# Will this change to a Trainium2 kernel pass its check?

The kernel runs 3 model parts in a row (whispe, codegen350, persimmon) on the 8 cores of one Trainium2 chip. It is written with Tile and Bass and kept as a source tree under src/, which a build step joins into one file. The check builds it, runs it in the instruction-level simulator with the race detector on, and compares the outputs with a reference. The source before the change passes.

## The change

~~~diff
--- a/src/codegen350/attend.py
+++ b/src/codegen350/attend.py
@@ -1,6 +1,8 @@
 from src.codegen350.config import SCALE, TOKENS
 from src.common import heads
 SHAPE = heads.Shape("codegen350", TOKENS, True, SCALE, scores=(0, 1), keys=(2, 3), mixed=4, row=5)
+RINGS = (("codegen350.scores", SHAPE.scores), ("codegen350.keys", SHAPE.keys))
+POOLS = ("scores", "keys")
 def block(kit, j):
     def put(j, turned):
         kit.nc.scalar.copy(kit.live.mix[:, j, :], turned[:].rearrange("p t q -> p (t q)"))
--- a/src/codegen350/down.py
+++ b/src/codegen350/down.py
@@ -1,4 +1,4 @@
-from src.codegen350.attend import SHAPE
+from src.codegen350.attend import POOLS, RINGS
 from src.codegen350.config import BLOCKS, HT
 from src.common.dims import COLS, KT, P, WIDTH
 from src.common.planner import ACT, DVE, NET, PE, Op, act, dve, net, pe
@@ -14,7 +14,7 @@
         w_o = kit.stream.get("codegen350.qkvo")[:, 3 * KT * P : 4 * KT * P]
         down = kit.stream.get("codegen350.down").rearrange("p (k c) -> p k c", c=WIDTH)
         rows, cols = slice(t * P, (t + 1) * P), slice(n * COLS, (n + 1) * COLS)
-        ps = self.ps[t, n] = kit.ps(*(("codegen350.keys", SHAPE.keys) if n else ("codegen350.scores", SHAPE.scores)), (P, COLS))
+        ps = self.ps[t, n] = kit.ps(*RINGS[n], (P, COLS))
         for m in range(HT):
             kit.nc.tensor.matmul(ps[:], lhsT=live.hid[:, m, self.j, rows], rhs=down[:, m, cols], start=m == 0, stop=False)
         kit.nc.tensor.matmul(ps[:], lhsT=live.mix[:, self.j, rows], rhs=w_o[:, cols], start=False, stop=True)
@@ -27,7 +27,7 @@
         out, puts = [], []
         for t in range(2):
             for n in range(WIDTH // COLS):
-                mm = Op(PE, pe(*[COLS] * (HT + 1)), lambda t=t, n=n: self.matmuls(t, n), list(needs), rank, patience, "keys" if n else "scores")
+                mm = Op(PE, pe(*[COLS] * (HT + 1)), lambda t=t, n=n: self.matmuls(t, n), list(needs), rank, patience, POOLS[n])
                 puts.append(Op(ACT if n else DVE, act(COLS) if n else dve(COLS), lambda t=t, n=n: self.put(t, n), [mm], rank, frees=[mm]))
                 out.append(mm)
         self.sent = Op(NET, net(1.0), self.send, list(puts), rank)
--- a/src/codegen350/enter.py
+++ b/src/codegen350/enter.py
@@ -1,4 +1,4 @@
-from src.codegen350.attend import SHAPE
+from src.codegen350.attend import POOLS, RINGS
 from src.codegen350.config import ROWS, TILES, TOKENS
 from src.common.dims import ACTF, ALU, BF16, COLS, HALF, KT, P
 from src.common.norms import Norm
@@ -24,7 +24,7 @@
         self.h = kit.live.h = kit.sb("codegen350.h")
     def flip(self, b):
         kit = self.kit
-        self.ps[b] = kit.ps(*(("codegen350.keys", SHAPE.keys) if b % 2 else ("codegen350.scores", SHAPE.scores)), (P, 2, TOKENS), dtype=BF16)
+        self.ps[b] = kit.ps(*RINGS[b % 2], (P, 2, TOKENS), dtype=BF16)
         for k in (2 * b, 2 * b + 1):
             for t in range(TILES):
                 mm = kit.nc.tensor.transpose(self.ps[b][:, k % 2, t * P : (t + 1) * P], kit.live.rows2[:, t, k * P : (k + 1) * P], kit.consts.eye)
@@ -40,7 +40,7 @@
     def ops(self, rank):
         out, self.puts = [], []
         for b in range(PAIRS):
-            flip = Op(PE, pe(*[P] * (2 * TILES)), lambda b=b: self.flip(b), [], rank, pool="keys" if b % 2 else "scores")
+            flip = Op(PE, pe(*[P] * (2 * TILES)), lambda b=b: self.flip(b), [], rank, pool=POOLS[b % 2])
             out.append(flip)
             for k in (2 * b, 2 * b + 1):
                 cost = act(TOKENS) if k % 2 else dve(TOKENS)
--- a/src/codegen350/finish.py
+++ b/src/codegen350/finish.py
@@ -1,19 +1,15 @@
 from src.codegen350.config import ROWS, TILES
 from src.common.dims import COLS, CORES, HALF, OWN, P, WIDTH
 from src.whispe.config import ROWS as Y0
-BANKS = (4, 5)
-def run(kit, j):
+def run(kit, j, n, ring):
     nc, live = kit.nc, kit.live
-    rows = slice(j * OWN, (j + 1) * OWN)
-    live.sum = []
-    for n in range(WIDTH // COLS):
-        cols = slice(n * COLS, (n + 1) * COLS)
-        ps = kit.ps("codegen350.sum", [BANKS[n]], (ROWS, COLS))
-        nc.tensor.matmul(ps[rows, :], lhsT=kit.consts.pick3[: Y0 + 1, rows], rhs=live.y0[: Y0 + 1, cols], start=True, stop=False)
-        for t in range(2):
-            fold = kit.consts.fold[:, t * OWN : (t + 1) * OWN]
-            nc.tensor.matmul(ps[rows, :], lhsT=fold, rhs=live.got[j][:, t, cols], start=False, stop=t == 1)
-        live.sum.append(ps)
+    rows, cols = slice(j * OWN, (j + 1) * OWN), slice(n * COLS, (n + 1) * COLS)
+    ps = kit.ps(*ring, (ROWS, COLS))
+    nc.tensor.matmul(ps[rows, :], lhsT=kit.consts.pick3[: Y0 + 1, rows], rhs=live.y0[: Y0 + 1, cols], start=True, stop=False)
+    for t in range(2):
+        fold = kit.consts.fold[:, t * OWN : (t + 1) * OWN]
+        live.gate3 = nc.tensor.matmul(ps[rows, :], lhsT=fold, rhs=live.got[j][:, t, cols], start=False, stop=t == 1)
+    live.sum[n] = ps
 def keep(kit, j, n):
     rows, cols = slice(j * OWN, (j + 1) * OWN), slice(n * COLS, (n + 1) * COLS)
     (kit.nc.vector.tensor_copy if n else kit.nc.scalar.copy)(kit.live.y1[rows, cols], kit.live.sum[n][rows, :])
--- a/src/codegen350/flow.py
+++ b/src/codegen350/flow.py
@@ -10,32 +10,38 @@
 from src.common.planner import SP, Op
 from src.persimmon import enter as enter3
 from src.persimmon.merge import Merge
+from src.whispe import finish as finish1
 WEIGHTS = 25.0
 def run(kit):
     kit.arena.stage("codegen350.run")
-    with Channel(kit, buffers(kit) + enter3.buffers(kit), 3) as channel:
+    with Channel(kit, finish1.buffers(kit) + buffers(kit) + enter3.buffers(kit), 4) as channel:
         planner.emit(ops(kit, channel), {**attend.SHAPE.pools()})
 def ops(kit, channel):
     live = kit.live
     live.hid, live.mix = kit.sb("codegen350.hid"), kit.sb("codegen350.mix")
     turn = Turn(kit)
     out = turn.ops(0)
-    gate = Op(SP, 0.0, lambda: kit.stream.pump(8, gate=live.gate2), out[:1])
+    def behind():
+        kit.stream.pump(4, gate=live.gate2)
+        finish1.send(kit, channel, live.gate2)
+        finish1.store(kit)
+    gate = Op(SP, 0.0, behind, out[:1])
     span = lambda j: (j * BLOCK, BLOCK)
     keys, first = qkv.Turned(kit, attend.SHAPE, qkv.K, 0, TOKENS), qkv.Turned(kit, attend.SHAPE, qkv.Q, *span(FIRST))
     last, values = qkv.Turned(kit, attend.SHAPE, qkv.Q, *span(LAST)), qkv.Values(kit, attend.SHAPE, qkv.V, 0, TOKENS)
-    out += [gate] + keys.ops(0, turn.puts) + first.ops(1, turn.puts) + values.ops(4, turn.puts) + last.ops(6, turn.puts)
+    out += [gate] + keys.ops(0, turn.puts) + first.ops(1, turn.puts) + values.ops(4, turn.puts) + last.ops(20, turn.puts)
     one, zero = attend.block(kit, FIRST), attend.block(kit, LAST)
+    ups = [Up(kit, FIRST), Up(kit, LAST)]
+    downs = [Down(kit, j, channel) for j in (FIRST, LAST)]
+    enter = enter3.Enter(kit, channel)
     out += one.ops(2, [values.last], keys.puts + first.puts)
-    out += zero.ops(8, [values.last], keys.puts + last.puts)
-    ups = [Up(kit, FIRST), Up(kit, LAST)]
-    out += ups[0].ops(9, 0.0, None, one.exps + zero.exps, turn.puts)
-    downs = [Down(kit, j, channel) for j in (FIRST, LAST)]
+    out += ups[0].ops(9, 0.0, None, one.exps, turn.puts)
     out += downs[0].ops(11, 0.0, ups[0].gelus + [one.last])
-    out += ups[1].ops(20, 0.25, ups[0], (), ())
-    enter = enter3.Enter(kit, channel)
     out += enter.ops(12, downs[0].sent)
-    out += downs[1].ops(22, 0.25, ups[1].gelus + [zero.last])
+    out += zero.ops(20, [values.last], keys.puts + last.puts, ups[0].gelus)
+    out += ups[1].ops(24, 0.1, ups[0], zero.exps, ())
+    out += downs[1].ops(26, 0.1, ups[1].gelus + [zero.last])
+    out.append(Op(SP, 0.0, lambda: kit.stream.pump(4, gate=live.gate3), enter.totals))
     out += Merge(kit).ops(18, WEIGHTS, [enter.sent])
     return out
 
--- a/src/codegen350/up.py
+++ b/src/codegen350/up.py
@@ -1,8 +1,7 @@
 from src.codegen350.config import HIDDEN, HT
 from src.common.dims import ACTF, BLOCK, KT, P
-from src.common.planner import ACT, PE, Op, act, pe
+from src.common.planner import ACT, PE, TABLE, Op, act, pe
 BANKS = (6, 7)
-TABLE = 1.3
 class Up:
     def __init__(self, kit, j):
         self.kit, self.j, self.ps = kit, j, {}
--- a/src/common/heads.py
+++ b/src/common/heads.py
@@ -1,6 +1,6 @@
 from dataclasses import dataclass
 from src.common.dims import ALU, BF16, BLOCK, COLS, HEAD, P
-from src.common.planner import ACT, DVE, NET, PE, Op, act, dve, pe
+from src.common.planner import ACT, DVE, NET, PE, TABLE, Op, act, dve, pe
 from src.common.softmax import EXTRA, divide, exp, max_to_row, row_max
 PITCH = HEAD + 2
 STEPS = BLOCK // P
@@ -106,11 +106,15 @@
         self.turned = self.kit.ps(self.a.name + ".keys", self.a.keys, (P, STEPS, P), dtype=BF16)
         for i in range(STEPS):
             self.kit.nc.tensor.transpose(self.turned[:, i, :], self.rows[:, i, :], self.kit.consts.eye)
-    def ops(self, rank, values=(), queries=()):
+    def ops(self, rank, values=(), queries=(), table=()):
         out, sums = [], []
         self.exps = []
         for h, u in enumerate(self.units):
             mine, ex = u.ops(rank + h, queries)
+            if table and h == 0:
+                ex[0].cost += TABLE
+            for op in ex:
+                op.after += list(table)
             self.exps += ex
             n = sum(self.a.seen(STEPS * self.j + i) // P for i in range(STEPS))
             first = [sums[0]] if h else []
--- a/src/common/planner.py
+++ b/src/common/planner.py
@@ -2,6 +2,7 @@
 from dataclasses import dataclass, field
 PE, ACT, DVE, POOL, SP, NET = "PE", "ACT", "DVE", "POOL", "SP", "NET"
 HOP = 0.08
+TABLE = 1.3
 def pe(*columns):
     return sum(n / 1950 + 0.01 for n in columns)
 def act(n, count=1):
--- a/src/common/softmax.py
+++ b/src/common/softmax.py
@@ -12,7 +12,7 @@
     nc = kit.nc
     nc.vector.reciprocal(rec[:], total)
     nc.vector.tensor_tensor(out, mixed, rec[:].to_broadcast(list(mixed.shape)), ALU.mult)
-def prepare(kit, name, memset, other=None):
+def operands(kit, name, memset):
     live = kit.live
     live.q = [kit.sb(f"{name}.q{h}") for h in range(2)]
     live.k = [kit.sb(f"{name}.k{h}") for h in range(2)]
@@ -20,7 +20,8 @@
     for t in (live.q, live.k):
         memset(t[0][HEAD:P, :], 0.0)
         memset(t[1][0:HEAD, :], 0.0)
+def ones(kit, memset):
     for h, at in enumerate(EXTRA):
-        (other or memset)(live.k[h][at : at + 1, :], 1.0)
-    (other or memset)(live.v[:, :, :, HEAD : HEAD + 1], 1.0)
+        memset(kit.live.k[h][at : at + 1, :], 1.0)
+    memset(kit.live.v[:, :, :, HEAD : HEAD + 1], 1.0)
 
--- a/src/persimmon/enter.py
+++ b/src/persimmon/enter.py
@@ -1,4 +1,5 @@
 from src.codegen350 import finish as finish2
+from src.codegen350.attend import POOLS, RINGS
 from src.codegen350.flow_dims import FIRST
 from src.common.dims import BF16, BLOCK, COLS, KT, OWN, P, WIDTH
 from src.common.norms import Norm
@@ -22,14 +23,15 @@
         self.kit.nc.gpsimd.tensor_copy(y1[LO:HI, WIDTH:IN], y1[LO:HI, :WIDTH])
     def ops(self, rank, got):
         norm, n = self.norm, self.n
-        total = Op(PE, pe(*[COLS] * 6), lambda: finish2.run(self.kit, FIRST), [got], rank)
-        stats = Op(DVE, 1.5, lambda: norm.stats([self.part(0), self.part(1)]), [total], rank)
+        self.kit.live.sum = {}
+        totals = self.totals = [Op(PE, pe(*[COLS] * 3), lambda i=i: finish2.run(self.kit, FIRST, i, RINGS[i]), [got], rank, pool=POOLS[i]) for i in range(2)]
+        stats = Op(DVE, 1.5, lambda: norm.stats([self.part(0), self.part(1)]), totals, rank)
         root = Op(POOL, 0.75, norm.root, [stats], rank)
         centers = [Op(DVE, dve(COLS), lambda: norm.center(n[LO:HI, :COLS], self.part(0)), [root], rank)]
         centers.append(Op(ACT, act(COLS), lambda: norm.center_act(n[LO:HI, COLS:], self.part(1)), [root], rank))
         self.sent = Op(NET, net(0.5), self.send, centers, rank)
-        keeps = [Op(DVE if i else ACT, dve(COLS) if i else act(COLS), lambda i=i: finish2.keep(self.kit, FIRST, i), centers, rank + 5) for i in range(2)]
-        return [total, stats, root, *centers, self.sent, *keeps, Op(POOL, 1.1, self.double, keeps, rank + 5)]
+        keeps = [Op(DVE if i else ACT, dve(COLS) if i else act(COLS), lambda i=i: finish2.keep(self.kit, FIRST, i), centers, rank + 1, frees=[totals[i]]) for i in range(2)]
+        return [*totals, stats, root, *centers, self.sent, *keeps, Op(POOL, 1.1, self.double, keeps, rank + 5)]
 def turn(kit):
     nc, live = kit.nc, kit.live
     live.ng = kit.sb("persimmon.h")
--- a/src/persimmon/flow.py
+++ b/src/persimmon/flow.py
@@ -5,31 +5,37 @@
 from src.common.exchange import Channel
 from src.persimmon import down, enter, finish, up
 from src.persimmon.config import HT, IN
-from src.whispe import finish as finish1
-LAST_WAIT = 10
+LAST_WAIT = 8
+EARLY = 3
+SUMS = (4, 5)
+LAG = 2
 def run(kit):
     kit.arena.stage("persimmon.up")
     chunks = IN // COLS
-    outs = finish1.buffers(kit) + finish2.buffers(kit) + finish.buffers(kit)
-    with Channel(kit, outs, 2 * chunks + 2) as channel:
+    outs = finish2.buffers(kit) + finish.buffers(kit)
+    with Channel(kit, outs, 2 * chunks + 1) as channel:
         enter.turn(kit)
         for m in range(HT):
             up.run(kit, m)
-            if m == 0:
-                finish1.send(kit, channel, kit.live.gate3)
-                finish1.store(kit)
-        finish2.run(kit, LAST)
-        for n in range(2):
-            finish2.keep(kit, LAST, n)
-        finish2.send(kit, channel)
-        finish2.store(kit)
+            if m == EARLY:
+                output2(kit, channel)
         kit.arena.stage("persimmon.down")
         for n in range(chunks):
             down.run(kit, n, channel)
-            if n:
-                finish.run(kit, n - 1)
-                finish.store(kit, n - 1, channel)
-        warm.matmuls(kit, 1, LAST_WAIT)
-        finish.run(kit, chunks - 1)
-        finish.store(kit, chunks - 1, channel)
+            if n >= LAG:
+                close(kit, n - LAG, channel)
+        for n in range(chunks - LAG, chunks):
+            if n == chunks - 1:
+                warm.matmuls(kit, 1, LAST_WAIT)
+            close(kit, n, channel)
+def output2(kit, channel):
+    for n in range(2):
+        finish2.run(kit, LAST, n, ("codegen350.sum", SUMS))
+    for n in range(2):
+        finish2.keep(kit, LAST, n)
+    finish2.send(kit, channel)
+    finish2.store(kit)
+def close(kit, n, channel):
+    finish.run(kit, n)
+    finish.store(kit, n, channel)
 
--- a/src/persimmon/up.py
+++ b/src/persimmon/up.py
@@ -6,9 +6,7 @@
         live.hid3 = kit.sb("persimmon.hid")
     ps = kit.ps("persimmon.up", BANKS, (P, BLOCK))
     for k in range(KT):
-        mm = nc.tensor.matmul(ps[:], lhsT=live.w[:, k, m * P : (m + 1) * P], rhs=live.ng[:, k, :], start=k == 0, stop=k == KT - 1)
-        if m == k == 0:
-            live.gate3 = mm
+        nc.tensor.matmul(ps[:], lhsT=live.w[:, k, m * P : (m + 1) * P], rhs=live.ng[:, k, :], start=k == 0, stop=k == KT - 1)
     r = kit.sb("persimmon.r")
     nc.scalar.activation(r[:], ps[:], ACTF.Relu, bias=live.bias[:, m : m + 1])
     nc.vector.tensor_tensor(live.hid3[:, m, :], r[:], r[:], ALU.mult)
--- a/src/schedule.py
+++ b/src/schedule.py
@@ -16,7 +16,7 @@
     *vecs.bufs("vecs2", FIRST, LAST),
     Buf("warm.act", (P, 1), F32, FIRST, LAST),
     Buf("y0", (config.ROWS + 1, WIDTH), BF16, FIRST, LAST),
-    Buf("y0all", (config.ROWS, CORES, WIDTH), BF16, plan3.UP, LAST),
+    Buf("y0all", (config.ROWS, CORES, WIDTH), BF16, plan2.RUN, plan2.RUN),
     Buf("y1", (config2.ROWS + 1, config3.IN), BF16, FIRST, LAST),
     Buf("y1all", (config2.ROWS, CORES, WIDTH), BF16, plan3.UP, LAST),
 ]
--- a/src/whispe/begin.py
+++ b/src/whispe/begin.py
@@ -20,9 +20,8 @@
     out_proj.load(kit)
     kit.stream.pump(AHEAD - 4)
 def run(kit, first, channel):
-    softmax.prepare(kit, "whispe", kit.nc.vector.memset, kit.nc.gpsimd.memset)
+    softmax.operands(kit, "whispe", kit.nc.vector.memset)
     ops = [Op(PE, 0.4, lambda: first.turn(0), ready=5.5, rank=1.5)]
-    ops += [Op(POOL, 1.1, lambda t=t: out_proj.own_rows(kit, t), rank=30, patience=1.0, ready=18.0) for t in range(TILES)]
     queries, keys, values = [], [], []
     for j in range(BLOCKS):
         block = norm_a.Block(kit, j)
@@ -32,5 +31,11 @@
         queries.append(q[1:])
         keys += k[1:]
         values += v
+        roots = block.roots
+    ones = Op(POOL, 1.6, lambda: softmax.ones(kit, kit.nc.gpsimd.memset), list(roots), 25)
+    ops.append(ones)
+    for t in range(TILES):
+        ops.append(Op(POOL, 1.1 if t else 6.0, lambda t=t: out_proj.own_rows(kit, t), [ones], 30))
+    keys.append(ones)
     planner.emit(ops + attend.ops(kit, channel, queries, keys, values), attend.SHAPE.pools())
 
--- a/src/whispe/flow.py
+++ b/src/whispe/flow.py
@@ -23,7 +23,8 @@
     out_proj.keep(kit)
 def mlp(kit):
     kit.arena.stage("whispe.ffn")
-    softmax.prepare(kit, "codegen350", kit.nc.gpsimd.memset)
+    softmax.operands(kit, "codegen350", kit.nc.gpsimd.memset)
+    softmax.ones(kit, kit.nc.gpsimd.memset)
     with Channel(kit, enter2.buffers(kit), 1) as channel:
         ffn.run(kit)
         kit.stream.pump(3)
--- a/src/whispe/norm_a.py
+++ b/src/whispe/norm_a.py
@@ -34,6 +34,7 @@
             out, center = [last], Op(DVE, 0.5, lambda: norm.center(n, x), [], rank)
         root = Op(POOL, 0.75, norm.root, [last], rank)
         center.after = [root]
+        self.root = root
         self.flipped = Op(PE, 0.9, self.flip, [center], rank)
         return out + [root, center, self.flipped]
 class Block:
@@ -54,6 +55,7 @@
     def ops(self, needs):
         out = [op for t in self.tiles for op in t.ops()]
         flips = [t.flipped for t in self.tiles]
+        self.roots = [t.root for t in self.tiles]
         self.puts = [Op(DVE if k // 4 else ACT, dve(BLOCK) if k // 4 else act(BLOCK), lambda k=k: self.put(k), flips + needs, PER * self.j + 1) for k in range(KT)]
         return out + self.puts
 
--- a/src/whispe/out_proj.py
+++ b/src/whispe/out_proj.py
@@ -8,13 +8,14 @@
     live = kit.live
     live.xo, live.hi, live.lo = kit.sb("whispe.xo"), kit.sb("whispe.hi"), kit.sb("whispe.lo")
     live.y0, live.y1 = kit.sb("y0"), kit.sb("y1")
-    live.pid = kit.nc.gpsimd.partition_id()
-    kit.nc.gpsimd.memset(live.y1[0:OWN, WIDTH:], 0.0)
 def load(kit):
     live, sync = kit.live, kit.nc.sync
+    kit.nc.vector.memset(live.y1[0:OWN, WIDTH:], 0.0)
     for tile, at, name in ((live.xo, ROWS, "whispe_b_o"), (live.hi, ROWS, "whispe_b_down"), (live.y0, ROWS, "codegen350_b_down"), (live.y1, 2 * OWN, "persimmon_b_down")):
         kit.stream.fetch(tile, [(tile[at : at + 1, :], kit.ins[name].rearrange("(o c) -> o c", o=1))], sync)
 def own_rows(kit, t):
+    if t == 0:
+        kit.live.pid = kit.nc.gpsimd.partition_id()
     rows = kit.ins["whispe_x"][bass.ds(kit.live.pid * HALF + t * P, HALF), :]
     kit.nc.gpsimd.dma_start(out=kit.live.xo[t * HALF : (t + 1) * HALF, :], in_=rows)
 def residual(kit):
~~~

## Review

The diff moves the FIRST block's output-1 sums from banks 4 and 5 into the scores and keys rings with pool names and a frees list; the LAST block's sums stay on banks 4 and 5 (SUMS). Which of PE order, pool slots and frees does src/common/planner.py, imported by the changed src/common/heads.py, actually enforce, and how does an emitted order follow from rank, ready, after and patience?

~~~text
$ cat -n src/common/planner.py | sed -n '1,80p'
1	from collections import defaultdict
2	from dataclasses import dataclass, field
3	PE, ACT, DVE, POOL, SP, NET = "PE", "ACT", "DVE", "POOL", "SP", "NET"
4	HOP = 0.08
5	def pe(*columns):
6	    return sum(n / 1950 + 0.01 for n in columns)
7	def act(n, count=1):
8	    return count * (0.2 + n * 0.00083)
9	def dve(n, count=1):
10	    return count * (0.08 + n * 0.00104)
11	def net(megabytes):
12	    return 3.5 + 3 * megabytes
13	@dataclass(eq=False)
14	class Op:
15	    engine: str
16	    cost: float
17	    emit: object
18	    after: list = field(default_factory=list)
19	    rank: float = 0.0
20	    patience: float = 0.0
21	    pool: str = None
22	    frees: list = field(default_factory=list)
23	    ready: float = 0.0
24	def order(ops, pools):
25	    end, busy, takes, freed_by = {}, defaultdict(float), defaultdict(list), {}
26	    for op in ops:
27	        for taker in op.frees:
28	            freed_by[taker] = op
29	    left, out = list(ops), []
30	    def start(op):
31	        if any(a not in end for a in op.after):
32	            return None
33	        at = max([busy[op.engine], op.ready] + [end[a] + (HOP if a.engine != op.engine else 0.0) for a in op.after])
34	        if op.pool and len(takes[op.pool]) >= pools[op.pool]:
35	            last = freed_by[takes[op.pool][-pools[op.pool]]]
36	            if last not in end:
37	                return None
38	            at = max(at, end[last] + HOP)
39	        return at
40	    while left:
41	        starts = [(at + op.patience, op.rank, at, i) for i, op in enumerate(left) if (at := start(op)) is not None]
42	        assert starts, "the stage's work waits for itself"
43	        _, _, at, i = min(starts)
44	        op = left.pop(i)
45	        end[op] = busy[op.engine] = at + op.cost
46	        if op.pool:
47	            takes[op.pool].append(op)
48	        out.append((at, op))
49	    out.sort(key=lambda x: x[0])
50	    return out, max(end.values())
51	def emit(ops, pools):
52	    ordered, length = order(ops, pools)
53	    for _, op in ordered:
54	        op.emit()
55	    print("PLAN", len(ops), round(length, 1), [round(at, 1) for at, op in ordered if op.engine == NET])
56	    return length
~~~

The planner simulates starts, takes a slot when its pool's older taker has been freed in the plan, asserts on stalls, and emits by planned start; hardware waits are left to other code. Following the changed import in src/common/heads.py: which banks and pool counts do the units use?

~~~text
$ cat -n src/common/heads.py | sed -n '1,80p'
1	from dataclasses import dataclass
2	from src.common.dims import ALU, BF16, BLOCK, COLS, HEAD, P
3	from src.common.planner import ACT, DVE, NET, PE, Op, act, dve, pe
4	from src.common.softmax import EXTRA, divide, exp, max_to_row, row_max
5	PITCH = HEAD + 2
6	STEPS = BLOCK // P
7	@dataclass(frozen=True)
8	class Shape:
9	    name: str
10	    tokens: int
11	    causal: bool
12	    scale: float
13	    scores: tuple
14	    keys: tuple
15	    mixed: int
16	    row: int
17	    def seen(self, t):
18	        return (t + 1) * P if self.causal else self.tokens
19	    def chunks(self, j):
20	        n = [self.seen(STEPS * j + i) for i in range(STEPS)]
21	        out = [[(i, 0, min(COLS, n[i]))] for i in range(STEPS)]
22	        rest = [(i, COLS, n[i] - COLS) for i in range(STEPS) if n[i] > COLS]
23	        return out + ([rest] if rest else [])
24	    def pools(self):
25	        return {"scores": len(self.scores), "keys": len(self.keys), "row": 1, "mixed": 1}
26	class Unit:
27	    def __init__(self, kit, a, j, h):
28	        self.kit, self.a, self.j, self.h = kit, a, j, h
29	        self.neg, self.ps, self.tiles = kit.sb(a.name + ".neg"), {}, {}
30	        self.chunks = a.chunks(j)
31	        split = len(self.chunks) > STEPS
32	        self.part = [kit.sb(a.name + ".max") for _ in range(2)] if split else [self.neg]
33	        self.pairs = a.seen(STEPS * j + 1) // (2 * P)
34	    def score(self, c):
35	        kit, a, nc, live = self.kit, self.a, self.kit.nc, self.kit.live
36	        ps = self.ps[c] = kit.ps(a.name + ".scores", a.scores, (P, COLS))
37	        for at, (i, first, n) in enumerate(self.chunks[c]):
38	            t = STEPS * self.j + i
39	            out, lhs = ps[:, at * n : (at + 1) * n], live.q[self.h][:, t * P : (t + 1) * P]
40	            nc.tensor.matmul(out, lhsT=lhs, rhs=live.k[self.h][:, first : first + n], start=True, stop=not a.causal, skip_group_check=True)
41	            if a.causal:
42	                nc.tensor.matmul(out[:, n - P :], lhsT=kit.consts.eye, rhs=kit.consts.mask, start=False, stop=True, skip_group_check=True)
43	    def max(self, c):
44	        i, _, n = self.chunks[c][0]
45	        m = len(self.chunks[c])
46	        row_max(self.kit, self.part[c // STEPS][:, i : i + m], self.ps[c][:, : m * n].rearrange("p (m n) -> p m n", m=m))
47	    def combine(self):
48	        self.kit.nc.vector.tensor_tensor(self.neg[:], self.part[0][:], self.part[1][:], ALU.min)
49	    def row(self):
50	        at = EXTRA[self.h]
51	        self.ps["row"] = self.kit.ps(self.a.name + ".row", [self.a.row], (P, BLOCK))
52	        for i in range(STEPS):
53	            max_to_row(self.kit, self.ps["row"][at : at + 1, i * P : (i + 1) * P], self.neg[:, i : i + 1], self.kit.consts.eye)
54	    def copy(self):
55	        at, j = EXTRA[self.h], self.j
56	        self.kit.nc.scalar.copy(self.kit.live.q[self.h][at : at + 1, j * BLOCK : (j + 1) * BLOCK], self.ps["row"][at : at + 1, :])
57	    def keys(self, pair):
58	        kit, a, j, nc, live = self.kit, self.a, self.j, self.kit.nc, self.kit.live
59	        ps = self.ps["keys", pair] = kit.ps(a.name + ".keys", a.keys, (P, 2, BLOCK))
60	        edge = a.causal and pair == j
61	        for i in range(2):
62	            t, c = 2 * pair + i, i * P if edge else 0
63	            rhs = live.q[self.h][:, j * BLOCK + c : (j + 1) * BLOCK]
64	            nc.tensor.matmul(ps[:, i, c:], lhsT=live.k[self.h][:, t * P : (t + 1) * P], rhs=rhs, start=True, stop=not edge, skip_group_check=True)
65	            if edge:
66	                nc.tensor.matmul(ps[:, i, c : c + P], lhsT=kit.consts.mask, rhs=kit.consts.eye, start=False, stop=True, skip_group_check=True)
67	    def exp(self, pair):
68	        kit, a, ps = self.kit, self.a, self.ps["keys", pair]
69	        p = self.tiles[pair] = kit.sb(a.name + ".p")
70	        if a.causal and pair == self.j:
71	            for i in range(2):
72	                exp(kit, p[:, i, i * P :], ps[:, i, i * P :], a.scale)
73	        else:
74	            exp(kit, p[:], ps[:], a.scale)
75	    def sums(self, block):
76	        a, h = self.a, self.h
77	        for i in range(STEPS):
78	            n = a.seen(STEPS * self.j + i) // P
79	            for t in range(n):
80	                lhs, rhs = self.tiles[t // 2][:, t % 2, i * P : (i + 1) * P], self.kit.live.v[:, t, h, : HEAD + 1]
~~~

The same file continues below line 80, where the changed hunk of the attention block lies. Which op takes and frees the keys slot for the turned tile, and which banks hold the mixed and row tiles?

~~~text
$ cat -n src/common/heads.py | sed -n '80,145p'
80	                lhs, rhs = self.tiles[t // 2][:, t % 2, i * P : (i + 1) * P], self.kit.live.v[:, t, h, : HEAD + 1]
81	                self.kit.nc.tensor.matmul(block.mixed[:, i, h, : HEAD + 1], lhsT=lhs, rhs=rhs, start=t == 0, stop=t == n - 1)
82	    def ops(self, rank, needs):
83	        cols = [sum(n for _, _, n in c) for c in self.chunks]
84	        score = [Op(PE, pe(n), lambda c=c: self.score(c), list(needs), rank, pool="scores") for c, n in enumerate(cols)]
85	        top = [Op(DVE, dve(n), lambda c=c: self.max(c), [score[c]], rank, frees=[score[c]]) for c, n in enumerate(cols)]
86	        if len(self.part) > 1:
87	            top.append(Op(DVE, 0.15, self.combine, list(top), rank))
88	        row = Op(PE, pe(P, P), self.row, list(top), rank, pool="row")
89	        copy = Op(ACT, act(BLOCK), self.copy, [row], rank, frees=[row])
90	        keys = [Op(PE, pe(BLOCK, BLOCK), lambda p=p: self.keys(p), [copy], rank, pool="keys") for p in range(self.pairs)]
91	        ex = [Op(ACT, act(2 * BLOCK), lambda p=p: self.exp(p), [keys[p]], rank, frees=[keys[p]]) for p in range(self.pairs)]
92	        return score + top + [row, copy] + keys + ex, ex
93	class Block:
94	    def __init__(self, kit, a, j, send=None, put=None):
95	        self.kit, self.a, self.j, self.send, self.put = kit, a, j, send, put
96	        self.units = [Unit(kit, a, j, h) for h in range(2)]
97	    def open(self):
98	        self.mixed, self.rows = self.kit.ps(self.a.name + ".mixed", [self.a.mixed], (P, STEPS, 2, PITCH)), self.kit.sb(self.a.name + ".rows")
99	        self.units[0].sums(self)
100	    def divide(self):
101	        groups = lambda ap: ap.rearrange("p i h e -> p (i h) e")
102	        mixed = self.mixed[:]
103	        out = self.rows[:].rearrange("p i (h e) -> p (i h) e", h=2)
104	        divide(self.kit, out, groups(mixed[:, :, :, :HEAD]), groups(mixed[:, :, :, HEAD : HEAD + 1]), self.kit.sb(self.a.name + ".rec"))
105	    def turn(self):
106	        self.turned = self.kit.ps(self.a.name + ".keys", self.a.keys, (P, STEPS, P), dtype=BF16)
107	        for i in range(STEPS):
108	            self.kit.nc.tensor.transpose(self.turned[:, i, :], self.rows[:, i, :], self.kit.consts.eye)
109	    def ops(self, rank, values=(), queries=()):
110	        out, sums = [], []
111	        self.exps = []
112	        for h, u in enumerate(self.units):
113	            mine, ex = u.ops(rank + h, queries)
114	            self.exps += ex
115	            n = sum(self.a.seen(STEPS * self.j + i) // P for i in range(STEPS))
116	            first = [sums[0]] if h else []
117	            sums.append(Op(PE, n * 0.035, (lambda: self.units[1].sums(self)) if h else self.open, ex + list(values) + first, rank + h, pool=None if h else "mixed"))
118	            out += mine + [sums[-1]]
119	        div = Op(DVE, 0.6, self.divide, list(sums), rank + 1, frees=[sums[0]])
120	        if self.send:
121	            self.last = Op(NET, 0.0, lambda: self.send(self.j, self.rows), [div], rank + 1)
122	            return out + [div, self.last]
123	        turn = Op(PE, pe(P, P), self.turn, [div], rank + 1, pool="keys")
124	        self.last = Op(ACT, act(BLOCK), lambda: self.put(self.j, self.turned), [turn], rank + 1, frees=[turn])
125	        return out + [div, turn, self.last]
~~~

Slots are taken by scores, keys, row and mixed ops and freed by exp, max, copy, divide and the final copy; mixed is bank 4 and row bank 5 in codegen350, also the new SUMS banks. Where are kit.ps, the arena stage, pump and fetch, gate2, gate3, y0all, the Channel, and every BANKS or kit.ps use defined?

~~~text
$ grep -rnE 'def (ps|sb|stage|pump|fetch|get|take|release)\b|kit\.ps\(|BANKS? =|gate2|gate3|y0all|Channel\(|class (Channel|Stream|Arena|Kit)' src
src/schedule.py:19:    Buf("y0all", (config.ROWS, CORES, WIDTH), BF16, plan3.UP, LAST),
src/common/flip.py:6:        ps = kit.ps(name, [b], (P, half, n), dtype=BF16)
src/common/warm.py:3:    ps = kit.ps("warm", [bank], (P, COLS))
src/common/kit.py:4:class Kit:
src/common/kit.py:10:    def sb(self, name):
src/common/kit.py:12:    def ps(self, name, banks, shape, **kw):
src/common/arena.py:36:class Arena:
src/common/arena.py:49:    def stage(self, name):
src/common/arena.py:52:    def take(self, name):
src/common/dims.py:12:BANK = 2048
src/common/vecs.py:21:        ps = self.kit.ps("vecs.turn", [bank], (P, P), dtype=BF16)
src/common/stream.py:16:class Stream:
src/common/stream.py:20:    def fetch(self, tile, pairs, queue, gate=None):
src/common/stream.py:28:    def pump(self, count, gate=None):
src/common/stream.py:45:    def get(self, name):
src/common/exchange.py:3:class Channel:
src/common/heads.py:36:        ps = self.ps[c] = kit.ps(a.name + ".scores", a.scores, (P, COLS))
src/common/heads.py:51:        self.ps["row"] = self.kit.ps(self.a.name + ".row", [self.a.row], (P, BLOCK))
src/common/heads.py:59:        ps = self.ps["keys", pair] = kit.ps(a.name + ".keys", a.keys, (P, 2, BLOCK))
src/common/heads.py:98:        self.mixed, self.rows = self.kit.ps(self.a.name + ".mixed", [self.a.mixed], (P, STEPS, 2, PITCH)), self.kit.sb(self.a.name + ".rows")
src/common/heads.py:106:        self.turned = self.kit.ps(self.a.name + ".keys", self.a.keys, (P, STEPS, P), dtype=BF16)
src/whispe/flow.py:11:    with Channel(kit, attend.buffers(kit), BLOCKS) as channel:
src/whispe/flow.py:27:    with Channel(kit, enter2.buffers(kit), 1) as channel:
src/whispe/norm_a.py:6:BANKS = ((4, 5), (6, 7))
src/whispe/norm_a.py:45:            self.ps = [self.kit.ps("whispe.turn", [b], (P, 4, BLOCK), dtype=BF16) for b in BANKS[self.j % 2]]
src/whispe/finish.py:8:    kit.live.y0all = kit.sb("y0all")
src/whispe/finish.py:9:    return [kit.live.y0all[:]]
src/whispe/finish.py:11:    channel.gather(kit.live.y0all[:], kit.live.y0[:ROWS, :], "R p c -> S p R c", gate)
src/whispe/finish.py:15:        kit.nc.sync.dma_start(out=rows, in_=kit.live.y0all[t * HALF : (t + 1) * HALF, :, :])
src/whispe/ffn.py:9:    ps, hid = kit.ps("whispe.up", UP, (P, PER, ROWS)), kit.sb("whispe.hid")
src/whispe/ffn.py:26:    live.down = [kit.ps("whispe.down", [b], (ROWS, COLS)) for b in DOWN]
src/whispe/out_proj.py:22:    live.out = [kit.ps("whispe.o", [b], (ROWS, COLS)) for b in OUT]
src/whispe/qkv.py:13:        self.ps = self.kit.ps("whispe.scores", SHAPE.scores, (P, 2, HEAD) if self.i == V else (P, n))
src/persimmon/down.py:3:BANKS = (4, 5, 6, 7)
src/persimmon/down.py:9:        ps = kit.ps("persimmon.down", BANKS, (P, COLS))
src/persimmon/flow.py:14:    with Channel(kit, outs, 2 * chunks + 2) as channel:
src/persimmon/flow.py:19:                finish1.send(kit, channel, kit.live.gate3)
src/persimmon/merge.py:4:BANK = 5
src/persimmon/merge.py:21:            self.ps = self.kit.ps("persimmon.bias", [BANK], (P, HT))
src/persimmon/enter.py:37:        ps = kit.ps("persimmon.turn", [bank], (P, HALF, BLOCK), dtype=BF16)
(59 lines in all)
~~~

The list gives kit.ps in src/common/kit.py, Channel in src/common/exchange.py, and src/persimmon/merge.py line 4 with bank 5, which is also the row bank of codegen350. With the zero block now placed after the enter ops, does Merge hold bank 5 over several ops, and do its ops take a pool slot or wait for the zero block?

~~~text
$ cat -n src/persimmon/merge.py | sed -n '1,60p'
1	from src.common.dims import ACTF, ALU, KT, P
2	from src.common.planner import ACT, DVE, PE, Op, act
3	from src.persimmon.config import HIDDEN, HT, PAIR
4	BANK = 5
5	def tile_of(kit, k):
6	    half, k = divmod(k, KT)
7	    slot = kit.stream.get(f"persimmon.up{k // PAIR}").rearrange("p (k c) -> p k c", c=HIDDEN)
8	    return slot[:, half * PAIR + k % PAIR, :]
9	class Merge:
10	    def __init__(self, kit):
11	        self.kit, self.half = kit, {}
12	        self.w = kit.live.w = kit.sb("persimmon.w")
13	    def scale(self, k):
14	        t = self.half[k] = self.kit.sb("persimmon.half")
15	        self.kit.nc.scalar.activation(t[:], tile_of(self.kit, k), ACTF.Copy, scale=self.kit.vecs.col("persimmon_g_m", k))
16	    def add(self, k):
17	        gain = self.kit.vecs.col("persimmon_g_m", KT + k)
18	        self.kit.nc.vector.scalar_tensor_tensor(self.w[:, k, :], tile_of(self.kit, KT + k), gain, self.half[k][:], ALU.mult, ALU.add)
19	    def products(self, m):
20	        if m == 0:
21	            self.ps = self.kit.ps("persimmon.bias", [BANK], (P, HT))
22	        for k in range(2 * KT):
23	            lhs, rhs = tile_of(self.kit, k)[:, m * P : (m + 1) * P], self.kit.vecs.col16("persimmon_b_m", k)
24	            self.kit.nc.tensor.matmul(self.ps[:, m : m + 1], lhsT=lhs, rhs=rhs, start=k == 0, stop=k == 2 * KT - 1)
25	    def bias(self):
26	        self.kit.live.bias = self.kit.sb("persimmon.bias")
27	        self.kit.nc.vector.tensor_tensor(self.kit.live.bias[:], self.ps[:], self.kit.vecs.span("persimmon_b_up"), ALU.add)
28	    def ops(self, rank, ready, needs):
29	        out, tens = [], []
30	        for k in range(KT):
31	            a = Op(ACT, act(HIDDEN), lambda k=k: self.scale(k), [], rank, 0.3, ready=ready + k)
32	            out += [a, Op(DVE, 1.35, lambda k=k: self.add(k), [a], rank, 0.3)]
33	        for m in range(HT):
34	            tens.append(Op(PE, 0.45, lambda m=m: self.products(m), list(needs) + tens[-1:], rank, 0.3, ready=ready + KT))
35	        return out + tens + [Op(DVE, 0.15, self.bias, list(tens), rank)]
~~~

Independent of the Merge lines, the grep pointed to line 12 of src/common/kit.py as the definition of kit.ps. To what does kit.ps hand the name and banks of a PSUM tile?

~~~text
$ cat -n src/common/kit.py | sed -n '1,40p'
1	from types import SimpleNamespace
2	from src.common.arena import Arena
3	from src.common.stream import Stream
4	class Kit:
5	    def __init__(self, tc, ins, outs, bufs, stages, loads):
6	        self.tc, self.nc, self.ins, self.outs = tc, tc.nc, ins, outs
7	        self.arena = Arena(tc, bufs, stages)
8	        self.stream = Stream(self, loads)
9	        self.live = SimpleNamespace()
10	    def sb(self, name):
11	        return self.arena.take(name)
12	    def ps(self, name, banks, shape, **kw):
13	        return self.arena.turn_of(name, banks, shape, **kw)
~~~

Line 49 of src/common/arena.py, from the grep, sets the arena stage that kit.sb and Buf lifetimes such as the moved y0all depend on. How does the arena place buffers and refuse overflow?

~~~text
$ cat -n src/common/arena.py | sed -n '1,75p'
1	from dataclasses import dataclass
2	from math import prod
3	from src.common.dims import BANK, BF16, F32
4	LIMIT = 207 * 1024
5	@dataclass(frozen=True)
6	class Buf:
7	    name: str
8	    shape: tuple
9	    dtype: object
10	    first: str
11	    last: str
12	    count: int = 1
13	    @property
14	    def bytes(self):
15	        size = prod(self.shape[1:]) * (2 if self.dtype is BF16 else 4)
16	        return -(-size // 32) * 32
17	def plan(bufs, stages):
18	    at = {s: i for i, s in enumerate(stages)}
19	    slots = [(b, i) for b in bufs for i in range(b.count)]
20	    slots.sort(key=lambda x: (-(at[x[0].last] - at[x[0].first] + 1) * x[0].bytes, x[0].name, x[1]))
21	    placed, out = [], {}
22	    for b, i in slots:
23	        lo, hi = at[b.first], at[b.last]
24	        assert lo <= hi, b
25	        taken = sorted((o, o + n) for o, n, l, h in placed if l <= hi and lo <= h)
26	        off = 0
27	        for s, e in taken:
28	            if off + b.bytes <= s:
29	                break
30	            off = max(off, e)
31	        placed.append((off, b.bytes, lo, hi))
32	        out[b.name, i] = off
33	    top = max(o + n for o, n, _, _ in placed)
34	    assert top <= LIMIT, f"the plan needs {top} bytes per partition"
35	    return out
36	class Arena:
37	    def __init__(self, tc, bufs, stages):
38	        self.bufs = {b.name: b for b in bufs}
39	        assert len(self.bufs) == len(bufs)
40	        self.offsets = plan(bufs, stages)
41	        self.at = {s: i for i, s in enumerate(stages)}
42	        self.now = 0
43	        self.turn = {}
44	        self.tc = tc
45	    def open(self, stack):
46	        self.sbuf = stack.enter_context(self.tc.sbuf_pool(name="arena", bufs=1))
47	        self.psum = stack.enter_context(self.tc.psum_pool(name="banks", bufs=1))
48	        return self
49	    def stage(self, name):
50	        assert self.at[name] >= self.now
51	        self.now = self.at[name]
52	    def take(self, name):
53	        b = self.bufs[name]
54	        assert self.at[b.first] <= self.now <= self.at[b.last], f"{name} is not planned for stage {self.now}"
55	        n = self.turn[name] = self.turn.get(name, -1) + 1
56	        return self.sbuf.tile(list(b.shape), b.dtype, name=f"{name}_{n}".replace(".", "_"), offset=self.offsets[name, n % b.count])
57	    def bank(self, name, index, shape, dtype=F32):
58	        n = self.turn[name] = self.turn.get(name, -1) + 1
59	        return self.psum.tile(list(shape), dtype, name=f"{name}_{n}".replace(".", "_"), offset=index * BANK)
60	    def turn_of(self, name, banks, shape, dtype=F32):
61	        n = self.turn.get(name, -1) + 1
62	        return self.bank(name, banks[n % len(banks)], shape, dtype)
~~~

Merge takes bank 5 across its products without a pool and its scale ops have no after list, just ready 25 onward; new tiles go by offset. The pump is now 4 behind gate2 and 4 behind the totals. Does Stream.get need the load to be pumped before, and which slot is a load placed in and gated on?

~~~text
$ cat -n src/common/stream.py | sed -n '1,70p'
1	from dataclasses import dataclass
2	from src.common.arena import Buf
3	from src.common.dims import BF16, P
4	from src.common.order import wait_for
5	SLOT = 4096
6	SLOTS = 16
7	SEMS = 12
8	TICKS = 16
9	@dataclass
10	class Load:
11	    name: str
12	    last: str
13	    views: list
14	def bufs(loads, first):
15	    return [Buf(f"ring{s}", (P, SLOT), BF16, first, loads[s::SLOTS][-1].last) for s in range(SLOTS)]
16	class Stream:
17	    def __init__(self, kit, loads):
18	        self.kit, self.slots, self.loads, self.next, self.ring = kit, {}, loads, 0, 0
19	        self.sems = [kit.tc.alloc_semaphore(f"stream{i}") for i in range(SEMS)]
20	    def fetch(self, tile, pairs, queue, gate=None):
21	        sem = self.sems[self.ring % SEMS]
22	        self.ring += 1
23	        with self.kit.tc.tile_critical(name="fetch", done={(sem, TICKS * len(pairs)): [tile[:]]}) as section:
24	            for out, view in pairs:
25	                queue.dma_start(out=out, in_=view).then_inc(sem, TICKS)
26	        if gate is not None:
27	            wait_for(self.kit, section, gate, "the exchange has the DMA engines")
28	    def pump(self, count, gate=None):
29	        for load in self.loads[self.next : self.next + count]:
30	            slot, at, pairs = self.kit.arena.take(f"ring{self.next % SLOTS}"), 0, []
31	            for view in load.views:
32	                n = 1
33	                for x in view.shape[1:]:
34	                    n *= x
35	                dst = slot[:, at : at + n]
36	                if len(view.shape) == 3:
37	                    dst = dst.rearrange("p (a b) -> p a b", a=view.shape[1])
38	                pairs.append((dst, view))
39	                at += n
40	            assert at <= SLOT, load.name
41	            self.fetch(slot, pairs, self.kit.nc.sync, gate)
42	            gate = None
43	            self.slots[load.name] = slot
44	            self.next += 1
45	    def get(self, name):
46	        return self.slots[name]
~~~

Stream.get is a dictionary look-up, filled when pump emits, and load n takes ring slot n modulo 16, over load n minus 16. Merge's scale ops can be emitted from plan time 25. In which order does src/schedule.py join the loads, and in which stages does y0all stand?

~~~text
$ cat -n src/schedule.py | sed -n '1,70p'
1	from contextlib import ExitStack
2	from concourse import mybir
3	from src.codegen350 import config as config2, flow as flow2, plan as plan2
4	from src.common import consts, stream, vecs
5	from src.common.arena import Buf
6	from src.common.dims import BF16, CORES, F32, P, WIDTH
7	from src.common.kit import Kit
8	from src.persimmon import config as config3, flow as flow3, plan as plan3
9	from src.whispe import begin, config, flow, plan
10	ENGINES = {mybir.EngineType.SP, mybir.EngineType.PE, mybir.EngineType.Activation, mybir.EngineType.DVE, mybir.EngineType.Pool}
11	STAGES = plan.STAGES + plan2.STAGES + plan3.STAGES
12	FIRST, LAST = STAGES[0], STAGES[-1]
13	SHARED = [
14	    *consts.bufs(FIRST, LAST),
15	    *vecs.bufs("vecs1", FIRST, plan.FFN),
16	    *vecs.bufs("vecs2", FIRST, LAST),
17	    Buf("warm.act", (P, 1), F32, FIRST, LAST),
18	    Buf("y0", (config.ROWS + 1, WIDTH), BF16, FIRST, LAST),
19	    Buf("y0all", (config.ROWS, CORES, WIDTH), BF16, plan3.UP, LAST),
20	    Buf("y1", (config2.ROWS + 1, config3.IN), BF16, FIRST, LAST),
21	    Buf("y1all", (config2.ROWS, CORES, WIDTH), BF16, plan3.UP, LAST),
22	]
23	def run(tc, ins, outs):
24	    with ExitStack() as stack:
25	        loads = config.loads(ins) + config2.loads(ins) + config3.loads(ins)
26	        bufs = SHARED + stream.bufs(loads, FIRST) + plan.BUFS + plan2.BUFS + plan3.BUFS
27	        kit = Kit(tc, ins, outs, bufs, STAGES, loads)
28	        kit.arena.open(stack)
29	        with tc.manual_schedule(engines=ENGINES):
30	            everything(kit)
31	def everything(kit):
32	    groups = [vecs.Vecs(kit, "vecs1", config.COLUMNS), vecs.Vecs(kit, "vecs2", config2.COLUMNS + config3.COLUMNS)]
33	    kit.vecs = vecs.Groups(groups)
34	    kit.consts = consts.Consts(kit)
35	    begin.loads(kit, *groups)
36	    flow.attention(kit, groups)
37	    flow.mlp(kit)
38	    flow2.run(kit)
39	    flow3.run(kit)
~~~

The schedule joins the loads of the three configs in order and runs everything under tc.manual_schedule. Which loads exist, which pump counts precede RUN, and which banks do persimmon's up and finish use?

~~~text
$ grep -rnE 'Load\(|loads = |pump\(|^(AHEAD|PAIR|PAIRS|HT|KT|HIDDEN|IN|ROWS|OWN|HALF|COLS|UP|OUT|DOWN|BANKS) =|BANKS?[],)]|stream\.get\(|warm\.matmuls|"persimmon\.(out|up|got|sum|part|all)"' src
src/schedule.py:25:        loads = config.loads(ins) + config2.loads(ins) + config3.loads(ins)
src/common/arena.py:3:from src.common.dims import BANK, BF16, F32
src/common/arena.py:59:        return self.psum.tile(list(shape), dtype, name=f"{name}_{n}".replace(".", "_"), offset=index * BANK)
src/common/dims.py:6:HALF = P // CORES
src/common/dims.py:7:OWN = 2 * HALF
src/common/dims.py:9:KT = WIDTH // P
src/common/dims.py:11:COLS = 512
src/common/stream.py:28:    def pump(self, count, gate=None):
src/common/softmax.py:3:ROWS = ((0, HEAD), (HEAD, P))
src/whispe/config.py:5:ROWS = BLOCKS * OWN
src/whispe/config.py:7:HIDDEN = 4096
src/whispe/config.py:15:    out = [Load("whispe.qkv", "whispe.begin", [k_tiles("w_q"), k_tiles("w_k"), k_tiles("w_v")])]
src/whispe/config.py:17:    out += [Load(f"whispe.o{h}", "whispe.out", [w_o[:, h * KT // 2 : (h + 1) * KT // 2, :]]) for h in range(2)]
src/whispe/config.py:21:        out.append(Load(f"whispe.up{c}", "whispe.ffn", [up[:, :, c * CHUNK : (c + 1) * CHUNK]]))
src/whispe/config.py:22:        out.append(Load(f"whispe.down{c}", "whispe.ffn", [down[:, c * per : (c + 1) * per, :]]))
src/whispe/flow.py:19:    warm.matmuls(kit, 5, WAIT)
src/whispe/flow.py:20:    out_proj.run(kit, lambda: warm.matmuls(kit, 5, NORM))
src/whispe/flow.py:21:    warm.matmuls(kit, 5, FLIPPED)
src/whispe/flow.py:22:    kit.stream.pump(9)
src/whispe/flow.py:29:        kit.stream.pump(3)
src/whispe/flow.py:33:    warm.matmuls(kit, 7, HANDOVER)
src/whispe/norm_a.py:6:BANKS = ((4, 5), (6, 7))
src/whispe/begin.py:6:AHEAD = 11
src/whispe/begin.py:12:    kit.stream.pump(1)
src/whispe/begin.py:15:    kit.stream.pump(2)
src/whispe/begin.py:19:    kit.stream.pump(2)
src/whispe/begin.py:21:    kit.stream.pump(AHEAD - 4)
src/whispe/ffn.py:8:    w = kit.stream.get(f"whispe.up{c}").rearrange("p (k c) -> p k c", c=CHUNK)
src/whispe/ffn.py:18:    w = kit.stream.get(f"whispe.down{c}").rearrange("p (k c) -> p k c", c=WIDTH)
src/whispe/out_proj.py:34:            w = kit.stream.get(f"whispe.o{k // (KT // 2)}").rearrange("p (k c) -> p k c", c=WIDTH)
src/whispe/qkv.py:11:        nc, h, w = self.kit.nc, self.kit.live.h, self.kit.stream.get("whispe.qkv")
src/persimmon/down.py:3:BANKS = (4, 5, 6, 7)
src/persimmon/down.py:6:    part = kit.sb("persimmon.part")
src/persimmon/down.py:7:    w = kit.stream.get(f"persimmon.down{n}").rearrange("p (k c) -> p k c", c=COLS)
src/persimmon/down.py:9:        ps = kit.ps("persimmon.down", BANKS, (P, COLS))
src/persimmon/config.py:3:IN = 2048
src/persimmon/config.py:4:HIDDEN = 1024
src/persimmon/config.py:5:HT = HIDDEN // P
src/persimmon/config.py:8:PAIR = 2
src/persimmon/config.py:13:    out = [Load(f"persimmon.up{u}", "codegen350.run", [up[:, h + PAIR * u : h + PAIR * (u + 1), :] for h in (0, half)]) for u in range(half // PAIR)]
(66 lines in all)
~~~

Pumps before RUN sum to 1 + 2 + 2 + 7 + 9 + 3 = 24, so persimmon loads follow; the lines did not show the codegen350 list, up's banks or finish. Under LAG = 2 in src/persimmon, how many copies of the received and sent buffers exist?

~~~text
$ grep -rnE 'Buf\(|kit\.sb\(|kit\.ps\(|channel\.|def buffers|return \[|^BANKS?|live\.(got|sum|all|recv|parts)|^[A-Z]+ = ' src/persimmon
src/persimmon/down.py:3:BANKS = (4, 5, 6, 7)
src/persimmon/down.py:6:    part = kit.sb("persimmon.part")
src/persimmon/down.py:9:        ps = kit.ps("persimmon.down", BANKS, (P, COLS))
src/persimmon/down.py:19:    return channel.swap(live.got3[n][:], part[:], "R (S p) t c -> S (R p) t c")
src/persimmon/config.py:3:IN = 2048
src/persimmon/config.py:4:HIDDEN = 1024
src/persimmon/config.py:5:HT = HIDDEN // P
src/persimmon/config.py:6:SPEC = {"persimmon_w_up": (None, AXES), "persimmon_b_up": (AXES,), "persimmon_w_down": (AXES, None)}
src/persimmon/config.py:7:COLUMNS = [f"persimmon_{x}" for x in ("g_m", "b_m", "b_up")]
src/persimmon/config.py:8:PAIR = 2
src/persimmon/merge.py:4:BANK = 5
src/persimmon/merge.py:12:        self.w = kit.live.w = kit.sb("persimmon.w")
src/persimmon/merge.py:14:        t = self.half[k] = self.kit.sb("persimmon.half")
src/persimmon/merge.py:21:            self.ps = self.kit.ps("persimmon.bias", [BANK], (P, HT))
src/persimmon/merge.py:26:        self.kit.live.bias = self.kit.sb("persimmon.bias")
src/persimmon/plan.py:4:STAGES = ["persimmon.up", "persimmon.down"]
src/persimmon/plan.py:6:BEFORE = "codegen350.run"
src/persimmon/plan.py:7:BUFS = [
src/persimmon/plan.py:8:    Buf("persimmon.half", (P, HIDDEN), F32, BEFORE, BEFORE, 2),
src/persimmon/plan.py:9:    Buf("persimmon.w", (P, KT, HIDDEN), BF16, BEFORE, UP),
src/persimmon/plan.py:10:    Buf("persimmon.bias", (P, HT), F32, BEFORE, UP),
src/persimmon/plan.py:11:    Buf("persimmon.ln.raw", (2 * OWN, 2, 6), F32, BEFORE, BEFORE),
src/persimmon/plan.py:12:    Buf("persimmon.ln.mv", (2 * OWN, 6), F32, BEFORE, BEFORE),
src/persimmon/plan.py:13:    Buf("persimmon.n", (2 * OWN, WIDTH), BF16, BEFORE, BEFORE),
src/persimmon/plan.py:14:    Buf("persimmon.rows", (P, 2, WIDTH), BF16, "codegen350.run", UP),
src/persimmon/plan.py:15:    Buf("persimmon.h", (P, KT, BLOCK), BF16, UP, UP),
src/persimmon/plan.py:16:    Buf("persimmon.r", (P, BLOCK), F32, UP, UP, 3),
src/persimmon/plan.py:17:    Buf("persimmon.hid", (P, HT, BLOCK), BF16, UP, DOWN),
src/persimmon/plan.py:18:    Buf("persimmon.part", (P, 2, COLS), BF16, DOWN, DOWN, 4),
src/persimmon/plan.py:19:    Buf("persimmon.got", (P, 2, COLS), BF16, UP, DOWN, 4),
src/persimmon/plan.py:20:    Buf("y2", (P, COLS), BF16, UP, DOWN),
src/persimmon/plan.py:21:    Buf("y2all", (P, CORES, COLS), BF16, UP, DOWN),
src/persimmon/enter.py:9:def buffers(kit):
src/persimmon/enter.py:10:    kit.live.rows3 = kit.sb("persimmon.rows")
src/persimmon/enter.py:11:    return [kit.live.rows3[:]]
src/persimmon/enter.py:15:        self.norm, self.n = Norm(kit, "persimmon.ln", LO, HI), kit.sb("persimmon.n")
src/persimmon/enter.py:17:        return self.kit.live.sum[i][LO:HI, :]
src/persimmon/enter.py:19:        self.channel.gather(self.kit.live.rows3[:], self.n[LO:HI, :], "R (t i) c -> S (R i) t c", t=2)
src/persimmon/enter.py:32:        return [total, stats, root, *centers, self.sent, *keeps, Op(POOL, 1.1, self.double, keeps, rank + 5)]
src/persimmon/enter.py:35:    live.ng = kit.sb("persimmon.h")
(54 lines in all)
~~~

Four copies each of persimmon.part and persimmon.got stand in the plan, four chunks need no reuse, so LAG = 2 overwrites none of them. The moved y0all now shares codegen350.run with persimmon.w and half. From the arena's 207 KB limit: which buffers, loads and sizes does src/codegen350 put in that stage?

~~~text
$ grep -rnE 'Buf\(|Load\(|^(STAGES|RUN|FFN|BEFORE|TOKENS|HIDDEN|HT|ROWS|TILES|BLOCKS|PAIRS|BANKS)\b.*=|def ops' src/codegen350
src/codegen350/down.py:26:    def ops(self, rank, patience, needs):
src/codegen350/config.py:3:TOKENS = 512
src/codegen350/config.py:4:BLOCKS = TOKENS // BLOCK
src/codegen350/config.py:5:ROWS = BLOCKS * OWN
src/codegen350/config.py:6:TILES = TOKENS // P
src/codegen350/config.py:7:HIDDEN = 512
src/codegen350/config.py:8:HT = HIDDEN // P
src/codegen350/config.py:16:        Load("codegen350.qkvo", "codegen350.run", [k_tiles("w_q"), k_tiles("w_k"), k_tiles("w_v"), k_tiles("w_o")]),
src/codegen350/config.py:17:        Load("codegen350.up", "codegen350.run", [k_tiles("w_up")]),
src/codegen350/config.py:18:        Load("codegen350.down", "codegen350.run", [k_tiles("w_down")]),
src/codegen350/flow.py:18:def ops(kit, channel):
src/codegen350/plan.py:6:STAGES = ["codegen350.enter", "codegen350.run"]
src/codegen350/plan.py:10:    Buf("codegen350.ln.raw", (ROWS, 2, 6), F32, ENTER, ENTER),
src/codegen350/plan.py:11:    Buf("codegen350.ln.mv", (ROWS, 6), F32, ENTER, ENTER),
src/codegen350/plan.py:12:    Buf("codegen350.n", (ROWS, WIDTH), BF16, ENTER, ENTER),
src/codegen350/plan.py:13:    Buf("codegen350.all", (P, TILES, WIDTH), BF16, "whispe.ffn", RUN),
src/codegen350/plan.py:14:    Buf("codegen350.h", (P, KT, TOKENS), BF16, RUN, RUN),
src/codegen350/plan.py:15:    Buf("codegen350.angles", (P, 2, TILES, ROT // 2), BF16, "whispe.begin", EARLY),
src/codegen350/plan.py:16:    Buf("codegen350.turned", (ROT // 2, 2, TOKENS), BF16, EARLY, EARLY),
src/codegen350/plan.py:17:    Buf("codegen350.cos", (P, TOKENS), BF16, EARLY, RUN),
src/codegen350/plan.py:18:    Buf("codegen350.sin", (P, TOKENS), BF16, EARLY, RUN),
src/codegen350/plan.py:19:    Buf("codegen350.byc", (P, TOKENS), BF16, RUN, RUN, 2),
src/codegen350/plan.py:20:    Buf("codegen350.bys", (P, TOKENS), BF16, RUN, RUN, 2),
src/codegen350/plan.py:21:    *[Buf(f"codegen350.{x}{h}", (P, TOKENS), BF16, "whispe.ffn", RUN) for x in "qk" for h in range(2)],
src/codegen350/plan.py:22:    Buf("codegen350.v", (P, TILES, 2, PITCH), BF16, "whispe.ffn", RUN),
src/codegen350/plan.py:23:    Buf("codegen350.neg", (P, 2), BF16, RUN, RUN, 4),
src/codegen350/plan.py:24:    Buf("codegen350.p", (P, 2, BLOCK), BF16, RUN, RUN, 6),
src/codegen350/plan.py:25:    Buf("codegen350.rec", (P, 4, 1), F32, RUN, RUN, 4),
src/codegen350/plan.py:26:    Buf("codegen350.rows", (P, 2, P), BF16, RUN, RUN, 2),
src/codegen350/plan.py:27:    Buf("codegen350.mix", (P, BLOCKS, BLOCK), BF16, RUN, RUN),
src/codegen350/plan.py:28:    Buf("codegen350.hid", (P, HT, BLOCKS, BLOCK), BF16, RUN, RUN),
src/codegen350/plan.py:29:    Buf("codegen350.part", (P, 2, WIDTH), BF16, RUN, RUN, 2),
src/codegen350/plan.py:30:    Buf("codegen350.got", (P, 2, WIDTH), BF16, RUN, RUN, 2),
src/codegen350/enter.py:7:PAIRS = KT // 2
src/codegen350/enter.py:40:    def ops(self, rank):
src/codegen350/up.py:4:BANKS = (6, 7)
src/codegen350/up.py:20:    def ops(self, rank, patience, before, exps, needs):
src/codegen350/finish.py:4:BANKS = (4, 5)
src/codegen350/qkv.py:35:    def ops(self, rank, needs):
src/codegen350/qkv.py:51:    def ops(self, rank, needs):
~~~

These lines gave the stage's buffers, not their offsets: 24 loads are pumped before it, y0all adds 16 KB beside persimmon.w at 16 KB; full placement was not computed. Still open are unread exchange semaphores, the whispe needs list, and the planned order of Merge and zero-block ops. Does the check on the changed kernel pass?

## Verdict

1. The change moves the first output-1 sum from banks 4 and 5 into the scores and keys rings, postpones the zero attention block, sends output 0 earlier and lags persimmon's closing by two.
2. Main risk: heads.py:98 opens mixed and line 51 opens row; attend.py:3 puts them on banks 4 and 5, which finish.py:4 used for the sums. The zero block can now overlap the sums. The diff takes RINGS with pool POOLS and frees each in keep, so planner.py:34-38 stops a third taker of a two-bank ring until a keep is planned. This collision is closed. The second sum uses (4, 5) after planner.emit has emitted the whole attention.
3. Merge holds bank 5 without a pool. Its products need enter.sent, while a zero row needs just its maxima, not the gelus; the row likely comes earlier. Open.
4. Zero exps wait for the gelus while their keys hold slots. Rank 20 against 2 likely keeps them behind block one. Open.
5. Loads: 24 precede the stage; get needs an earlier pump. With four to come at gate2, Merge's weights are likely in; the ring has 16 slots.
6. y0all: 16 KB more in RUN, likely under the 207 KB limit; placement is open.
7. LAG: got and part have four copies, so reuse is closed.
8. Unread: exchange semaphores and whispe's needs list. Both are open, with nothing seen that breaks them.

Forecast: passes.

## The check

~~~text
tile_stack_whispe_codegen350_persimmon.py: 45 modules, 1517 lines
Relative error of output 0 in the simulator: 3.338e-03
Relative error of output 1 in the simulator: 4.806e-03
Relative error of output 2 in the simulator: 5.592e-03
1 passed
~~~

## What the pass rests on

The changed kernel passed. On banks 4 and 5 the first two sums would likely meet the zero block's mixed or row tile. What NET start times do the PLAN lines of check.log give for the codegen350 stage?

~~~text
$ grep -rnE PLAN check.log
(not printed)
~~~

Independently of the log, src/codegen350/up.py line 20 from the earlier grep defines the ops that make the gelus the zero block's exps now await. What must end before the second Up's matmuls and gelus, and what does an Up cost on PE and ACT, so that the zero block's mixed tile can be placed against the sums?

~~~text
$ cat -n src/codegen350/up.py | sed -n '1,45p'
1	from src.codegen350.config import HIDDEN, HT
2	from src.common.dims import ACTF, BLOCK, KT, P
3	from src.common.planner import ACT, PE, TABLE, Op, act, pe
4	BANKS = (6, 7)
5	class Up:
6	    def __init__(self, kit, j):
7	        self.kit, self.j, self.ps = kit, j, {}
8	    def matmuls(self, m, part):
9	        kit, b = self.kit, m // 2
10	        w = kit.stream.get("codegen350.up").rearrange("p (k c) -> p k c", c=HIDDEN)
11	        if m % 2 == part == 0:
12	            self.ps[b] = kit.ps("codegen350.up", [BANKS[b]], (P, 2, BLOCK))
13	        for k in range(part * KT // 2, (part + 1) * KT // 2):
14	            rhs = kit.live.h[:, k, self.j * BLOCK : (self.j + 1) * BLOCK]
15	            kit.nc.tensor.matmul(self.ps[b][:, m % 2, :], lhsT=w[:, k, m * P : (m + 1) * P], rhs=rhs, start=k == 0, stop=k == KT - 1)
16	    def gelu(self, m):
17	        out, bias = self.kit.live.hid[:, m, self.j, :], self.kit.vecs.col("codegen350_b_up", m)
18	        self.kit.nc.scalar.activation(out, self.ps[m // 2][:, m % 2, :], ACTF.Gelu_apprx_tanh, bias=bias)
19	    def ops(self, rank, patience, before, exps, needs):
20	        out, self.gelus = [], []
21	        for m in range(HT):
22	            for part in range(2):
23	                after = out[-1:] + list(needs) + (before.gelus[m // 2 * 2 : m // 2 * 2 + 2] if before else [])
24	                out.append(Op(PE, pe(*[BLOCK] * (KT // 2)), lambda m=m, part=part: self.matmuls(m, part), after, rank, patience))
25	        for m, mm in enumerate(out[1::2]):
26	            cost = act(BLOCK) + (TABLE if exps and m == 0 else 0.0)
27	            self.gelus.append(Op(ACT, cost, lambda m=m: self.gelu(m), [mm] + list(exps) + self.gelus[-1:], rank + 1))
28	        return out + self.gelus
~~~

The logs give NET starts 29.5, 40.9 and 47.5, so the first sums, after a 6.5 exchange from 29.5, start near 36.0, when the zero block is likely past. The diff raised the Channel count from 3 to 4 for finish1.send. What does src/common/exchange.py do with the buffers and the count?

~~~text
$ cat -n src/common/exchange.py | sed -n '1,60p'
1	from src.common.dims import GROUPS
2	from src.common.order import wait_for
3	class Channel:
4	    def __init__(self, kit, outs, sems, stream=None):
5	        self.kit = kit
6	        self.guard = kit.tc.collective(replica_groups=GROUPS, shared_outs=outs, sems=sems, stream=stream)
7	    def __enter__(self):
8	        self.cc = self.guard.__enter__()
9	        self.free = list(self.cc.sems)
10	        return self
11	    def __exit__(self, *args):
12	        return self.guard.__exit__(*args)
13	    def _send(self, dst, src, gate=None, **how):
14	        sem = self.free.pop(0)
15	        inc = self.cc.remote_dma_broadcast_einops(dst, src, remote_sem=sem, **how)
16	        if gate is not None:
17	            wait_for(self.kit, self.cc.last_trigger, gate, "the DMA engines are another exchange's")
18	        return self.cc.wait_inc(sem, inc, acquire=[dst])
19	    def gather(self, dst, src, pattern, gate=None, **sizes):
20	        return self._send(dst, src, gate, repeat=pattern, sizes=sizes or None)
21	    def swap(self, dst, src, pattern, **sizes):
22	        return self._send(dst, src, rearrange=pattern, sizes=sizes or None)
~~~

Channel takes one semaphore per exchange from a list of the given count, so four sends need four. The choice to test is instead the separate ring banks of the first two sums: diff lines of persimmon/enter.py show both read together and kept until keep. With both sums placed on bank 4, can Tile's scheduler still order the second sum?

RINGS[i] puts the two first sums on different banks, sum 0 in the scores ring and sum 1 in the keys ring, and both stay live until their keep ops. On the single bank 4 the second sum's tile must wait for the release of the first. The first is still to be read by its center and keep ops; these follow root and stats, and stats reads both sums. Thus PE waits for DVE and ACT, while these wait for the second sum.

~~~diff
--- a/src/persimmon/enter.py
+++ b/src/persimmon/enter.py
@@ -24,7 +24,7 @@
     def ops(self, rank, got):
         norm, n = self.norm, self.n
         self.kit.live.sum = {}
-        totals = self.totals = [Op(PE, pe(*[COLS] * 3), lambda i=i: finish2.run(self.kit, FIRST, i, RINGS[i]), [got], rank, pool=POOLS[i]) for i in range(2)]
+        totals = self.totals = [Op(PE, pe(*[COLS] * 3), lambda i=i: finish2.run(self.kit, FIRST, i, ("codegen350.sum", [4])), [got], rank, pool=POOLS[i]) for i in range(2)]
         stats = Op(DVE, 1.5, lambda: norm.stats([self.part(0), self.part(1)]), totals, rank)
         root = Op(POOL, 0.75, norm.root, [stats], rank)
         centers = [Op(DVE, dve(COLS), lambda: norm.center(n[LO:HI, :COLS], self.part(0)), [root], rank)]
~~~

The build should stop in Tile's scheduler with a deadlock.

~~~text
tile_stack_whispe_codegen350_persimmon.py: 45 modules, 1517 lines
E   concourse.bass_interp.DeadlockException: Deadlock detected!
E   Tile codegen350_sum_0_1888 (needed by I-1889, InstMatmult from src/codegen350/finish.py:8) is waiting for a slot of tag 'offset=8192 bytes=2048 bufs=1 align_bytes=32' of pool 'banks' (bufs=1); all of that tag's slots are held by codegen350_mixed_1_1872.
E   If the tiles on a line above must be live at the same time, raise bufs= for their tag or give some of them another tag.
E   If tiles on the same bytes must be live at the same time, give one of them other bytes, for example with offset= or a larger ring window.
Core 0 deadlocked waiting for tile slot codegen350_sum_0_1888 (space=PSUM, bytes=262144, tag=Some("offset=8192 bytes=2048 bufs=1 align_bytes=32_banks_98")) in I-1889
(cores stuck: [0]; every core's waits and its program are in check.log)
1 failed
~~~

## Why

The changed kernel passed with the first two sums on the scores and keys rings, banks 0 to 3, while src/codegen350/attend.py keeps mixed on bank 4. With both sums on bank 4, Tile's scheduler deadlocked at the build: codegen350_sum_0, needed by the matmul at finish.py:8, waited for the slot held by codegen350_mixed_1. The printed message does not show which use of mixed_1 was outstanding, and the run tests neither bank 5 nor the planner's pool and frees entries.

The try slipped in taking the zero block to be likely past when the sums start: mixed_1 still held bank 4, so the first sum was itself stuck.

In these versions the first sums held on banks 4 and 5 with the zero block at rank 8, and on the rings with it at rank 20, where both on mixed's bank 4 failed.

Read before the verdict: src/common/planner.py:1-80, src/common/heads.py:1-80, src/common/heads.py:80-145, src/persimmon/merge.py:1-60, src/common/kit.py:1-40, src/common/arena.py:1-75, src/common/stream.py:1-70, src/schedule.py:1-70.
